# Will this change to a Trainium2 kernel pass its check?

The kernel runs 3 model parts in a row (gemma1b, dsv2, olmo1) on the 8 cores of one Trainium2 chip. It is written with Tile and Bass and kept as a source tree under src/, which a build step joins into one file. The check builds it, runs it in the instruction-level simulator with the race detector on, and compares the outputs with a reference. The source before the change passes.

## The change

~~~diff
--- a/src/common/setup.py
+++ b/src/common/setup.py
@@ -1,7 +1,7 @@
 import numpy as np
 from concourse import bass, mybir
 from src.common.arena import BF16, F32, WEIGHT, half
-from src.common.consts import ALU, EPS, FAR, GAINS, LATER, ROWS
+from src.common.consts import ALU, FAR, GAINS, LATER, LOG_EXP, ROWS
 from src.common import tables
 I32 = mybir.dt.int32
 AT = WEIGHT + 138496
@@ -24,6 +24,7 @@
     return t
 def load_first(nc, ins, c, t):
     nc.scalar.dma_start(c.ident32[:], t.tables[:, 0:128])
+    nc.scalar.preload_act_table_set(LOG_EXP)
     for name, (first, rows, _, _) in GAINS.items():
         if first < LATER:
             nc.scalar.dma_start(t.grow[first : first + rows, :], ins[name].rearrange("(r d) -> r d", d=128))
@@ -55,14 +56,9 @@
             dve.up(nc.vector.tensor_scalar(c.gain[:, at : at + count], got[:, at - first : at - first + count], added, factor, ALU.add, ALU.mult))
 def fill_first(nc, lanes, arena, c, t):
     b = arena.banks
-    uses = [c.eps, c.ident, c.ones, c.ident32, c.gain, c.cos1, c.sin1, c.cosq, c.sinq, t.grow, t.own, t.query, b[0], b[2]]
+    uses = [c.ident, c.gain, c.cos1, c.sin1, c.cosq, c.sinq, t.grow, t.own, t.query, b[0], b[2]]
     with lanes.section("setup", uses) as s:
         pe, act, dve = s.pe, s.act, s.dve
-        nc.vector.memset(c.ones[:], 1.0)
-        for i, value in enumerate(EPS):
-            nc.vector.memset(c.eps[:, i : i + 1], value)
-        ident = dve.up(nc.vector.tensor_copy(c.ident[:], c.ident32[:]))
-        nc.tensor.wait_ge(dve.sem, ident)
         rows = pe.up(nc.tensor.transpose(half(b[0])[:, 0:LATER], t.grow[:LATER, :], c.ident[:LATER, :LATER]))
         for i in range(2):
             last = nc.tensor.transpose(half(b[2])[:, 64 * i : 64 * i + 48], t.own[:48, i, :], c.ident[:48, :48])
--- a/src/common/softmax.py
+++ b/src/common/softmax.py
@@ -1,15 +1,20 @@
 from src.common.consts import ACT, ALU
 LOW = -3.0e38
-def rows(nc, s, bank, mask, masked, p, normed, st, ready, scale=1.0):
+def exps(nc, s, groups, scale=1.0):
     act, dve = s.act, s.dve
-    nc.vector.wait_ge(s.pe.sem, ready)
-    top = dve.up(nc.vector.tensor_tensor_reduce(masked, bank, mask, 1.0, LOW, ALU.add, ALU.max, st[:, 0:1]))
-    nc.vector.wait_ge(dve.sem, top)
-    top = dve.up(nc.vector.tensor_scalar(st[:, 1:2], st[:, 0:1], -scale, None, ALU.mult))
-    nc.scalar.wait_ge(dve.sem, top)
-    got = act.up(nc.scalar.activation(p, masked, ACT.Exp, bias=st[:, 1:2], scale=scale, accum_out=st[:, 2:3]))
-    nc.vector.wait_ge(act.sem, got)
-    inv = dve.up(nc.vector.reciprocal(st[:, 3:4], st[:, 2:3]))
-    nc.vector.wait_ge(dve.sem, inv)
-    return dve.up(nc.vector.tensor_scalar(normed, p, st[:, 3:4], None, ALU.mult))
+    tops = []
+    for bank, mask, masked, _, st, ready in groups:
+        nc.vector.wait_ge(s.pe.sem, ready)
+        top = dve.up(nc.vector.tensor_tensor_reduce(masked, bank, mask, 1.0, LOW, ALU.add, ALU.max, st[:, 0:1]))
+        nc.vector.wait_ge(dve.sem, top)
+        tops.append(dve.up(nc.vector.tensor_scalar(st[:, 1:2], st[:, 0:1], -scale, None, ALU.mult)))
+    counts = []
+    for (_, _, masked, p, st, _), top in zip(groups, tops):
+        nc.scalar.wait_ge(dve.sem, top)
+        counts.append(act.up(nc.scalar.activation(p, masked, ACT.Exp, bias=st[:, 1:2], scale=scale)))
+    return counts
+def sums(nc, ones, bank, weights, tiles):
+    for k in range(tiles):
+        last = nc.tensor.matmul(bank, ones[:, :], weights(k), start=k == 0, stop=k == tiles - 1)
+    return last
 
--- a/src/dsv2/mix.py
+++ b/src/dsv2/mix.py
@@ -1,16 +1,24 @@
-from src.common import ffn
+from src.common import ffn, softmax
+from src.common.consts import ALU
 from src.dsv2.config import TILES
 def run(env, m):
-    nc, lanes, c, b = env.nc, env.lanes, env.c, env.banks
-    with lanes.section("dsv2.mix", [m.v, m.pt, m.mix, m.wo, m.part, *b[:6]]) as s:
+    nc, c, b = env.nc, env.c, env.banks
+    with env.lanes.section("dsv2.mix", [m.v, m.pt, m.inv, m.mix, m.wo, m.part, c.ones, *b[:7]]) as s:
         pe, dve = s.pe, s.dve
-        ready = []
+        for h in range(2):
+            total = softmax.sums(nc, c.ones, b[6][:, 256 * h : 256 * h + 256], lambda k: m.pt[:, h, k, :], 2)
+        total = pe.up(total)
         for h in range(2):
             for k in range(2):
                 last = nc.tensor.matmul(b[h][:, :256], m.v[:, k, 128 * h : 128 * h + 128], m.pt[:, h, k, :], start=k == 0, stop=k == 1)
-            full = pe.up(last)
-            nc.vector.wait_ge(pe.sem, full)
-            ready.append(dve.up(nc.vector.tensor_copy(m.mix[:, h, :], b[h][:, :256])))
+            pe.up(last)
+        nc.vector.wait_ge(pe.sem, total)
+        inv = dve.up(nc.vector.reciprocal(m.inv[:].rearrange("p h q -> p (h q)"), b[6][:, :]))
+        nc.vector.wait_ge(dve.sem, inv)
+        ready = []
+        for h in range(2):
+            nc.vector.wait_ge(pe.sem, total + 1 + h)
+            ready.append(dve.up(nc.vector.tensor_tensor(m.mix[:, h, :], b[h][:, :256], m.inv[:, h, :], ALU.mult)))
         ffn.lower(
             nc, s, b[2:6], range(TILES), 2,
             lambda n, k: m.wo[:, k, 128 * n : 128 * n + 128],
--- a/src/dsv2/plan.py
+++ b/src/dsv2/plan.py
@@ -28,8 +28,8 @@
     "t": (A + 47008, [128, 2, 256], F32),
     "sm": (W + 146688, [128, 4, 256], F32),
     "st": (A + 53888, [128, 16], F32),
-    "p": (W + 138496, [128, 4, 256], F32),
-    "pn": (W + 142592, [128, 4, 256], BF16),
+    "p": (W + 138496, [128, 4, 256], BF16),
+    "inv": (W + 140544, [128, 2, 256], F32),
     "pt": (W + 144640, [128, 2, 2, 256], BF16),
     "part": (A + 37088, [128, 8, 16, 32], BF16),
     "sums": (A + 22848, [128, 8, 16, 32], BF16),
--- a/src/dsv2/scores.py
+++ b/src/dsv2/scores.py
@@ -2,21 +2,22 @@
 from src.common.arena import half
 def run(env, m):
     nc, lanes, c, b = env.nc, env.lanes, env.c, env.banks
-    with lanes.section("dsv2.scores", [m.q, m.kn, m.kr, m.sm, m.p, m.pn, m.pt, m.st, c.mask2, c.ident, *b[:6]]) as s:
+    with lanes.section("dsv2.scores", [m.q, m.kn, m.kr, m.sm, m.p, m.pt, m.st, c.mask2, c.ident, *b[:6]]) as s:
         pe, act, dve = s.pe, s.act, s.dve
-        full = []
+        groups = []
         for i in range(4):
             h, q = i // 2, slice(128 * (i % 2), 128 * (i % 2) + 128)
             nc.tensor.matmul(b[i][:, :256], m.q[:, h, q], m.kn[:, h, :], start=True, stop=False)
-            full.append(pe.up(nc.tensor.matmul(b[i][:, :256], m.q[:, 2, q], m.kr[:, h, :], start=False, stop=True)))
+            full = pe.up(nc.tensor.matmul(b[i][:, :256], m.q[:, 2, q], m.kr[:, h, :], start=False, stop=True))
+            groups.append((b[i][:, :256], c.mask2[:, i % 2, :], m.sm[:, i, :], m.p[:, i, :], m.st[:, 2 * i : 2 * i + 2], full))
+        counts = softmax.exps(nc, s, groups)
         for i in range(4):
             h, at = i // 2, 128 * (i % 2)
-            done = softmax.rows(nc, s, b[i][:, :256], c.mask2[:, i % 2, :], m.sm[:, i, :], m.p[:, i, :], m.pn[:, i, :], m.st[:, 4 * i : 4 * i + 4], full[i])
-            nc.tensor.wait_ge(dve.sem, done)
+            nc.tensor.wait_ge(act.sem, counts[i])
             for k in range(2):
-                last = nc.tensor.transpose(half(b[4 + h])[:, 256 * k + at : 256 * k + at + 128], m.pn[:, i, 128 * k : 128 * k + 128], c.ident[:, :])
+                last = nc.tensor.transpose(half(b[4 + h])[:, 256 * k + at : 256 * k + at + 128], m.p[:, i, 128 * k : 128 * k + 128], c.ident[:, :])
             flipped = pe.up(last)
             if i % 2:
-                nc.scalar.wait_ge(pe.sem, flipped)
-                act.up(nc.scalar.copy(m.pt[:, h, :, :].rearrange("p k q -> p (k q)"), half(b[4 + h])[:, :512]))
+                nc.vector.wait_ge(pe.sem, flipped)
+                dve.up(nc.vector.tensor_copy(m.pt[:, h, :, :].rearrange("p k q -> p (k q)"), half(b[4 + h])[:, :512]))
 
--- a/src/gemma1b/entry.py
+++ b/src/gemma1b/entry.py
@@ -1,32 +1,43 @@
 from concourse import bass
 from src.common import norms
 from src.common.arena import half
-from src.common.consts import ALU, gain
+from src.common.consts import ALU, EPS, gain
 from src.gemma1b.config import OWN, TILES, TURN
 def load(nc, ins, m, pid):
     nc.sync.dma_start(m.xo[:OWN, :], ins["gemma1b_x"].rearrange("(j c) d -> c j d", c=8)[bass.ds(pid, 1), :, :].rearrange("o j d -> (o j) d"))
-def run(env, m):
+def root(env, m):
     nc, lanes, c, b = env.nc, env.lanes, env.c, env.banks
-    with lanes.section("gemma.entry", [m.xo, m.xt, m.sq, m.xg, m.rs, m.hmine, c.ident, c.ones, c.gain, c.eps, b[6], b[7]]) as s:
+    with lanes.section("gemma.root", [m.xo, m.xt, m.sq, m.rs, c.ident, c.ident32, c.ones, c.eps, b[6], b[7]]) as s:
         pe, act, dve = s.pe, s.act, s.dve
+        nc.vector.memset(c.ones[:], 1.0)
+        for i, value in enumerate(EPS):
+            nc.vector.memset(c.eps[:, i : i + 1], value)
+        ident = dve.up(nc.vector.tensor_copy(c.ident[:], c.ident32[:]))
+        nc.tensor.wait_ge(dve.sem, ident)
         for k in range(TILES):
             last = nc.tensor.transpose(half(b[6])[:, 48 * k : 48 * k + 48], m.xo[:OWN, 128 * k : 128 * k + 128], c.ident[:OWN, :OWN])
         own = pe.up(last)
-        nc.vector.wait_ge(pe.sem, own)
-        xt = dve.up(nc.vector.tensor_copy(m.xt[:].rearrange("p n t -> p (n t)"), half(b[6])[:, 0:432]))
-        nc.scalar.wait_ge(dve.sem, xt)
-        sq = act.up(norms.squares(nc, m.sq[:], m.xt[:]))
-        nc.vector.wait_ge(dve.sem, xt)
-        xg = dve.up(nc.vector.tensor_tensor(m.xg[:], m.xt[:], norms.over_tokens(gain(c, "gemma1b_g_a"), OWN), ALU.mult))
+        flat = lambda t: t[:].rearrange("p n t -> p (n t)")
+        nc.scalar.wait_ge(pe.sem, own)
+        sq = act.up(norms.squares(nc, flat(m.sq), half(b[6])[:, 0:432]))
+        nc.vector.wait_ge(act.sem, sq)
+        dve.up(nc.vector.tensor_copy(flat(m.xt), half(b[6])[:, 0:432]))
         nc.tensor.wait_ge(act.sem, sq)
         total = pe.up(norms.total(nc, c.ones, b[7][:, :OWN], lambda k: m.sq[:, k, :], TILES))
-        root = norms.root(nc, s, m.rs[:], b[7][:, :OWN], c.eps[:, 0:1], (pe, total))
-        nc.vector.wait_ge(act.sem, root)
+        norms.root(nc, s, m.rs[:], b[7][:, :OWN], c.eps[:, 0:1], (pe, total))
+def run(env, m):
+    nc, lanes, c = env.nc, env.lanes, env.c
+    with lanes.section("gemma.entry", [m.xt, m.xg, m.rs, m.hmine, c.gain]) as s:
+        dve = s.dve
+        xg = dve.up(nc.vector.tensor_tensor(m.xg[:], m.xt[:], norms.over_tokens(gain(c, "gemma1b_g_a"), OWN), ALU.mult))
         nc.vector.wait_ge(dve.sem, xg)
         halves = lambda ap: ap.rearrange("p n (s t) -> p s n t", s=2)
         for i in range(2):
             got = dve.up(nc.vector.tensor_tensor(m.hmine[:, i, :, :], halves(m.xg[:])[:, i, :, :], norms.over_tiles(m.rs[:, TURN * i : TURN * i + TURN], TILES), ALU.mult))
         nc.vector.wait_ge(dve.sem, got)
-        copies = m.hmine[:, 0:2, :, :].rearrange("p s n t -> p (s n t)").unsqueeze(1).to_broadcast([128, 3, 432])
-        dve.up(nc.vector.tensor_copy(m.hmine[:, 2:8, :, :].rearrange("p (r s) n t -> p r (s n t)", r=3), copies))
+        nc.scalar.wait_ge(dve.sem, got)
+        pair = lambda ap: ap.rearrange("p s n t -> p (s n t)")
+        copies = pair(m.hmine[:, 0:2, :, :]).unsqueeze(1).to_broadcast([128, 2, 432])
+        dve.up(nc.vector.tensor_copy(m.hmine[:, 2:6, :, :].rearrange("p (r s) n t -> p r (s n t)", r=2), copies))
+        s.act.up(nc.scalar.copy(pair(m.hmine[:, 6:8, :, :]), pair(m.hmine[:, 0:2, :, :])))
 
--- a/src/gemma1b/mix.py
+++ b/src/gemma1b/mix.py
@@ -1,15 +1,20 @@
-from src.common import ffn
+from src.common import ffn, softmax
+from src.common.consts import ALU
 from src.gemma1b.config import QUERIES as Q, TILES
 def run(env, m):
     nc, b = env.nc, env.banks
-    with env.lanes.section("gemma.mix", [m.v, m.pt, m.mix, m.wo, m.yhead, b[0], b[1], b[3], *b[4:8]]) as s:
+    with env.lanes.section("gemma.mix", [m.v, m.pt, m.inv, m.mix, m.wo, m.yhead, env.c.ones, *b]) as s:
         ready = []
+        total = s.pe.up(softmax.sums(nc, env.c.ones, b[2][:, :Q], lambda i: m.pt[:, i, :], 3))
+        nc.vector.wait_ge(s.pe.sem, total)
+        inv = s.dve.up(nc.vector.reciprocal(m.inv[:], b[2][:, :Q]))
         for part in range(2):
             for i in range(3):
                 last = nc.tensor.matmul(b[part][:, :Q], m.v[:, i, 128 * part : 128 * part + 128], m.pt[:, i, :], start=i == 0, stop=i == 2)
             full = s.pe.up(last)
             nc.vector.wait_ge(s.pe.sem, full)
-            ready.append(s.dve.up(nc.vector.tensor_copy(m.mix[:, part, :], b[part][:, :Q])))
+            nc.vector.wait_ge(s.dve.sem, inv)
+            ready.append(s.dve.up(nc.vector.tensor_tensor(m.mix[:, part, :], b[part][:, :Q], m.inv[:], ALU.mult)))
         ffn.lower(
             nc, s, b[3:8], range(TILES), 2,
             lambda n, k: m.wo[:, k, 128 * n : 128 * n + 128],
--- a/src/gemma1b/plan.py
+++ b/src/gemma1b/plan.py
@@ -26,8 +26,8 @@
     "qrs": (A + 19008, [128, 192], F32),
     "qt": (A + 19776, [128, 2, 192], BF16),
     "sm": (A + 20544, [128, 2, 384], F32),
-    "p": (A + 23616, [128, 2, 384], F32),
-    "pn": (A + 26688, [128, 2, 384], BF16),
+    "p": (A + 23616, [128, 2, 384], BF16),
+    "inv": (A + 25152, [128, 192], F32),
     "pt": (A + 28224, [128, 3, 192], BF16),
     "st": (A + 29376, [128, 16], F32),
     "mix": (A + 29440, [128, 2, 192], BF16),
--- a/src/gemma1b/scores.py
+++ b/src/gemma1b/scores.py
@@ -4,21 +4,15 @@
 ROWS = 2 * OWN
 def run(env, m):
     nc, lanes, c, b = env.nc, env.lanes, env.c, env.banks
-    uses = [m.qt, m.kvall, m.vt, m.v, m.sm, m.p, m.pn, m.pt, m.st, c.mask1, c.ident, *b[:5]]
+    uses = [m.qt, m.kvall, m.vt, m.v, m.sm, m.p, m.pt, m.st, c.mask1, c.ident, *b[:5]]
     with lanes.section("gemma.scores", uses) as s:
         pe, act, dve = s.pe, s.act, s.dve
         ready = []
+        packed = dve.up(nc.vector.tensor_copy(m.vt[:].rearrange("p n (c t) -> p c n t", c=8), m.kvall[:, :, 2:4, :]))
         for g in range(2):
             for part in range(2):
                 last = nc.tensor.matmul(b[g][:ROWS, :384], m.qt[:, part, ROWS * g : ROWS * g + ROWS], m.kvall[:, :, part, :], start=part == 0, stop=part == 1)
-                if g + part == 0:
-                    env.stream.tick()
             ready.append(pe.up(last))
-        packed = dve.up(nc.vector.tensor_copy(m.vt[:].rearrange("p n (c t) -> p c n t", c=8), m.kvall[:, :, 2:4, :]))
-        done = []
-        for g in range(2):
-            st = m.st[:ROWS, 4 * g : 4 * g + 4]
-            done.append(softmax.rows(nc, s, b[g][:ROWS, :384], c.mask1[:ROWS, g, :], m.sm[:ROWS, g, :], m.p[:ROWS, g, :], m.pn[:ROWS, g, :], st, ready[g]))
         nc.tensor.wait_ge(dve.sem, packed)
         for i in range(3):
             for part in range(2):
@@ -26,16 +20,13 @@
         values = pe.up(last)
         nc.scalar.wait_ge(pe.sem, values)
         act.up(nc.scalar.copy(m.v[:].rearrange("p i e -> p (i e)"), half(b[4])[:, :768]))
+        groups = [(b[g][:ROWS, :384], c.mask1[:ROWS, g, :], m.sm[:ROWS, g, :], m.p[:ROWS, g, :], m.st[:ROWS, 2 * g : 2 * g + 2], ready[g]) for g in range(2)]
+        counts = softmax.exps(nc, s, groups)
         for g in range(2):
-            nc.tensor.wait_ge(dve.sem, done[g])
+            nc.tensor.wait_ge(act.sem, counts[g])
             for i in range(3):
-                last = nc.tensor.transpose(half(b[2 + g])[:, ROWS * i : ROWS * i + ROWS], m.pn[:ROWS, g, 128 * i : 128 * i + 128], c.ident[:ROWS, :ROWS])
+                last = nc.tensor.transpose(half(b[2 + g])[:, ROWS * i : ROWS * i + ROWS], m.p[:ROWS, g, 128 * i : 128 * i + 128], c.ident[:ROWS, :ROWS])
             flipped = pe.up(last)
-            dst, src = m.pt[:, :, ROWS * g : ROWS * g + ROWS], half(b[2 + g])[:, 0 : 3 * ROWS].rearrange("p (i q) -> p i q", i=3)
-            if g:
-                nc.vector.wait_ge(pe.sem, flipped)
-                dve.up(nc.vector.tensor_copy(dst, src))
-            else:
-                nc.scalar.wait_ge(pe.sem, flipped)
-                act.up(nc.scalar.copy(dst, src))
+            nc.vector.wait_ge(pe.sem, flipped)
+            dve.up(nc.vector.tensor_copy(m.pt[:, :, ROWS * g : ROWS * g + ROWS], half(b[2 + g])[:, 0 : 3 * ROWS].rearrange("p (i q) -> p i q", i=3)))
 
--- a/src/olmo1/config.py
+++ b/src/olmo1/config.py
@@ -3,6 +3,7 @@
 PAIRS = HEADS * SEQS
 SCALE = 0.088388348
 def cached(pair):
-    h, seq = divmod(pair, SEQS)
-    return seq * HEADS + h
+    h, col = divmod(pair, SEQS)
+    core, token = divmod(col, OWN)
+    return (8 * token + core) * HEADS + h
 
--- a/src/olmo1/mix.py
+++ b/src/olmo1/mix.py
@@ -1,14 +1,22 @@
 from src.common.consts import ALU
 from src.olmo1.config import PAIRS, cached
 def run(env, m):
-    nc, lanes, c, b = env.nc, env.lanes, env.c, env.banks
-    with lanes.section("olmo.mix", [m.v, m.pt, m.vt, m.t, m.mix, b[4], b[5]]) as s:
+    nc, b = env.nc, env.banks
+    with env.lanes.section("olmo.mix", [m.v, m.pt, m.vt, m.t, m.inv, m.mix, b[4], b[5]]) as s:
         pe, dve = s.pe, s.dve
         for pair in range(PAIRS):
             last = nc.tensor.matmul(b[5][:, pair : pair + 1], m.v[:, cached(pair), :], m.pt[:, pair : pair + 1], start=True, stop=True)
         full = pe.up(last)
-        t = dve.up(nc.vector.tensor_tensor(m.t[:], m.vt[:], b[4][:, :PAIRS], ALU.mult))
+        new, past = b[4][:, :PAIRS], b[4][:, 128 : 128 + PAIRS]
+        t = dve.up(nc.vector.tensor_copy(m.inv[:], new))
         nc.vector.wait_ge(dve.sem, t)
+        t = dve.up(nc.vector.tensor_tensor(m.inv[:], m.inv[:], past, ALU.add))
+        fresh = dve.up(nc.vector.tensor_tensor(m.t[:], m.vt[:], new, ALU.mult))
+        nc.vector.wait_ge(dve.sem, t)
+        inv = dve.up(nc.vector.reciprocal(m.inv[:], m.inv[:]))
         nc.vector.wait_ge(pe.sem, full)
-        dve.up(nc.vector.tensor_tensor(m.mix[:].rearrange("p h t -> p (h t)"), b[5][:, :PAIRS], m.t[:], ALU.add))
+        nc.vector.wait_ge(dve.sem, max(fresh, inv))
+        t = dve.up(nc.vector.tensor_tensor(m.t[:], m.t[:], b[5][:, :PAIRS], ALU.add))
+        nc.vector.wait_ge(dve.sem, t)
+        dve.up(nc.vector.tensor_tensor(m.mix[:].rearrange("p h t -> p (h t)"), m.t[:], m.inv[:], ALU.mult))
 
--- a/src/olmo1/output.py
+++ b/src/olmo1/output.py
@@ -4,7 +4,7 @@
 def residual(env, m):
     nc, c, b = env.nc, env.c, env.banks
     with env.lanes.section("olmo.residual", [m.res, m.resp, m.x, c.ident, b[4]]) as s:
-        packed = s.dve.up(nc.vector.tensor_copy(m.resp[:].rearrange("p n (t r) -> p r n t", r=8), m.res[:]))
+        packed = s.dve.up(nc.vector.tensor_copy(m.resp[:].rearrange("p n (r t) -> p r n t", r=8), m.res[:]))
         nc.tensor.wait_ge(s.dve.sem, packed)
         for n in range(2):
             last = nc.tensor.transpose(half(b[4])[:SEQS, 128 * n : 128 * n + 128], m.resp[:, n, :], c.ident[:, :])
@@ -23,5 +23,7 @@
 def buffer(env):
     return env.nc.dram_tensor("y2_all", [8, SEQS, 256], BF16)
 def store(env, every, out):
-    env.nc.sync.dma_start(out.rearrange("b (r n) -> r b n", r=8), every[:, :, :])
+    rows = every.rearrange("r (c j) n -> r c j n", c=8)
+    for r in range(8):
+        env.nc.sync.dma_start(out.rearrange("(j c) (r n) -> r c j n", c=8, r=8)[r], rows[r])
 
--- a/src/olmo1/plan.py
+++ b/src/olmo1/plan.py
@@ -21,8 +21,8 @@
     "prod": (A + 16736, [128, 96], F32),
     "s": (A + 17120, [128, 96], F32),
     "st": (A + 17504, [128, 16], F32),
-    "p": (A + 17568, [128, 128], F32),
-    "pn": (A + 18080, [128, 128], BF16),
+    "p": (A + 17568, [128, 128], BF16),
+    "inv": (A + 17824, [128, 96], F32),
     "pt": (A + 18336, [128, 96], BF16),
     "new": (A + 18528, [128, 128], F32),
     "t": (A + 19040, [128, 96], F32),
--- a/src/olmo1/scores.py
+++ b/src/olmo1/scores.py
@@ -1,42 +1,37 @@
+from concourse import mybir
+from src.common.arena import half
 from src.common.consts import ACT, ALU
-from src.common.arena import half
 from src.olmo1.config import PAIRS, SCALE, cached
-from concourse import mybir
-def run(env, m):
-    nc, lanes, c, b = env.nc, env.lanes, env.c, env.banks
-    uses = [m.k, m.qr, m.s, m.st, m.p, m.pn, m.pt, m.new, c.ident, c.ident32, b[0], b[1], b[2], b[3], b[4]]
-    with lanes.section("olmo.scores", uses) as s:
-        pe, act, dve = s.pe, s.act, s.dve
+def products(env, m):
+    nc, c, b = env.nc, env.c, env.banks
+    with env.lanes.section("olmo.products", [m.k, m.qr, m.s, c.ident32, b[0], b[1]]) as s:
         for pair in range(PAIRS):
             last = nc.tensor.matmul(b[0][:, pair : pair + 1], m.k[:, cached(pair), :], m.qr[:, pair : pair + 1], start=True, stop=True)
-        full = pe.up(last)
-        nc.vector.wait_ge(pe.sem, full)
-        copied = dve.up(nc.vector.tensor_copy(m.s[:], b[0][:, :PAIRS]))
-        nc.tensor.wait_ge(dve.sem, copied)
-        rows = pe.up(nc.tensor.transpose(b[1][:PAIRS, :128], m.s[:, :], c.ident32[:, :]))
+        full = s.pe.up(last)
+        nc.vector.wait_ge(s.pe.sem, full)
+        copied = s.dve.up(nc.vector.tensor_copy(m.s[:], b[0][:, :PAIRS]))
+        nc.tensor.wait_ge(s.dve.sem, copied)
+        s.pe.up(nc.tensor.transpose(b[1][:PAIRS, :128], m.s[:, :], c.ident32[:, :]))
+def weights(env, m):
+    nc, b = env.nc, env.banks
+    with env.lanes.section("olmo.weights", [m.st, m.p, m.new, b[1], b[3]]) as s:
+        act, dve = s.act, s.dve
         st = lambda i: m.st[:PAIRS, i : i + 1]
-        nc.vector.wait_ge(pe.sem, rows)
         a = dve.up(nc.vector.reduce_max(st(0), b[1][:PAIRS, :128], axis=mybir.AxisListType.X))
         nc.vector.wait_ge(dve.sem, a)
         a = dve.up(nc.vector.tensor_tensor(st(1), st(0), b[3][:PAIRS, 0:1], ALU.max))
         nc.vector.wait_ge(dve.sem, a)
         a = dve.up(nc.vector.tensor_scalar(st(2), st(1), -SCALE, None, ALU.mult))
         nc.scalar.wait_ge(dve.sem, a)
-        act.up(nc.scalar.activation(m.p[:PAIRS, :], b[1][:PAIRS, :128], ACT.Exp, bias=st(2), scale=SCALE, accum_out=st(3)))
-        e = act.up(nc.scalar.activation(st(4), b[3][:PAIRS, 0:1], ACT.Exp, bias=st(2), scale=SCALE))
-        nc.vector.wait_ge(act.sem, e)
-        a = dve.up(nc.vector.tensor_tensor(st(5), st(3), st(4), ALU.add))
-        nc.vector.wait_ge(dve.sem, a)
-        a = dve.up(nc.vector.reciprocal(st(6), st(5)))
-        nc.vector.wait_ge(dve.sem, a)
-        a = dve.up(nc.vector.tensor_scalar(m.pn[:PAIRS, :], m.p[:PAIRS, :], st(6), None, ALU.mult))
-        nc.tensor.wait_ge(dve.sem, a)
-        flipped = pe.up(nc.tensor.transpose(half(b[2])[:, :PAIRS], m.pn[:PAIRS, :], c.ident[:PAIRS, :PAIRS]))
-        nc.scalar.wait_ge(pe.sem, flipped)
-        act.up(nc.scalar.copy(m.pt[:], half(b[2])[:, :PAIRS]))
-        a = dve.up(nc.vector.tensor_tensor(st(7), st(4), st(6), ALU.mult))
-        nc.vector.wait_ge(dve.sem, a)
-        a = dve.up(nc.vector.tensor_copy(m.new[:PAIRS, :], st(7).to_broadcast([PAIRS, 128])))
-        nc.tensor.wait_ge(dve.sem, a)
-        pe.up(nc.tensor.matmul(b[4][:, :PAIRS], m.new[:PAIRS, :], c.ident32[:PAIRS, :PAIRS], start=True, stop=True))
+        act.up(nc.scalar.activation(m.p[:PAIRS, :], b[1][:PAIRS, :128], ACT.Exp, bias=st(2), scale=SCALE))
+        act.up(nc.scalar.activation(m.new[:PAIRS, :], b[3][:PAIRS, 0:1].to_broadcast([PAIRS, 128]), ACT.Exp, bias=st(2), scale=SCALE))
+def flip(env, m):
+    nc, c, b = env.nc, env.c, env.banks
+    with env.lanes.section("olmo.flip", [m.p, m.pt, m.new, c.ident, c.ident32, c.ones, b[2], b[4]]) as s:
+        flipped = s.pe.up(nc.tensor.transpose(half(b[2])[:, :PAIRS], m.p[:PAIRS, :], c.ident[:PAIRS, :PAIRS]))
+        nc.vector.wait_ge(s.pe.sem, flipped)
+        copied = s.dve.up(nc.vector.tensor_copy(m.pt[:], half(b[2])[:, :PAIRS]))
+        nc.tensor.matmul(b[4][:, :PAIRS], m.new[:PAIRS, :], c.ident32[:PAIRS, :PAIRS], start=True, stop=True)
+        nc.tensor.wait_ge(s.dve.sem, copied)
+        s.pe.up(nc.tensor.matmul(b[4][:, 128 : 128 + PAIRS], c.ones[:, :], m.pt[:, :], start=True, stop=True))
 
--- a/src/olmo1/token.py
+++ b/src/olmo1/token.py
@@ -10,7 +10,7 @@
             for h in range(HEADS):
                 at = PAIRS * (i % 2) + SEQS * h
                 for k in range(TILES):
-                    last = nc.tensor.matmul(bank[:, at : at + SEQS], w[:, k, 128 * h : 128 * h + 128], m.hall[:, :, k, :].rearrange("p c t -> p t c"), start=k == 0, stop=k == TILES - 1)
+                    last = nc.tensor.matmul(bank[:, at : at + SEQS], w[:, k, 128 * h : 128 * h + 128], m.hall[:, :, k, :], start=k == 0, stop=k == TILES - 1)
             if i:
                 full = pe.up(last)
             if i == 1:
--- a/src/schedule.py
+++ b/src/schedule.py
@@ -43,7 +43,7 @@
     with tc.manual_schedule():
         gemma_attention(env, g, d, t)
         gemma_ffn(env, g, d)
-        dsv2_attention(env, d, g)
+        dsv2_attention(env, d, g, o)
         dsv2_out(env, d, g, o)
         d_ffn.first(env, d)
         env.stream.gate()
@@ -57,9 +57,10 @@
     pid = nc.sync.partition_id()
     g_entry.load(nc, env.ins, g, pid)
     setup.load_own(nc, env.ins, env.c, t, pid)
-    stream.run(g_layer.attention_loads(env, g))
-    nc.scalar.preload_act_table_set(LOG_EXP)
+    *first, wo = g_layer.attention_loads(env, g)
+    stream.run(first)
     with Round(tc, [g.hq[:], g.kvall[:], g.ysums[:], g.hall[:]]) as r:
+        g_entry.root(env, g)
         setup.fill_first(nc, env.lanes, env.arena, env.c, t)
         g_entry.run(env, g)
         r.scatter(0, g.hmine[:])
@@ -69,6 +70,7 @@
         setup.mask(nc, env.lanes, env.c, t)
         g_queries.run(env, g)
         stream.gate()
+        stream.batch(*wo)
         stream.run(g_layer.lift_loads(env, g))
         g_scores.run(env, g)
         g_mix.run(env, g)
@@ -88,32 +90,34 @@
     stream.batch(*more["w_kv"])
     stream.batch(*more["w_q"])
     d_ffn.prepare(env, d)
-    stream.batch(d_layer.lift_loads(env, d)[0])
+    stream.batch(*d_layer.lift_loads(env, d)[:2])
     g_ffn.lower(env, g)
-def dsv2_attention(env, d, g):
+def dsv2_attention(env, d, g, o):
     nc, tc, stream = env.nc, env.tc, env.stream
     more = d_layer.lift_loads(env, d)
     with Round(tc, [g.sumsa[:], d.hall[:], d.latall[:]]) as r:
         r.scatter(0, g.parta[:])
         d_layer.pack(env, d)
         nc.scalar.preload_act_table_set(GELU)
-        g_ffn.lift_piece(env, g, 0, 6)
+        g_ffn.lift_piece(env, g, 0, 3)
         nc.scalar.preload_act_table_set(LOG_EXP)
         g_fold.run(env, g, second=False)
         stream.gate()
-        stream.batch(*more[1:3])
+        stream.batch(*more[2:4])
         d_entry.run(env, d)
         r.gather(1, d.h[:])
         d_latent.run(env, d)
         r.gather(2, d.lat[:])
         nc.scalar.preload_act_table_set(GELU)
-        g_ffn.lift_piece(env, g, 6, 7)
+        g_ffn.lift_piece(env, g, 3, 7)
         nc.scalar.preload_act_table_set(LOG_EXP)
         d_queries.run(env, d)
         stream.gate()
-        stream.batch(*more[3:])
+        stream.batch(*more[4:])
         d_ffn.prepare_lower(env, d)
         stream.batch(*d_layer.lower_loads(env, d))
+        stream.batch(*o_layer.loads(env, o)["k0"])
+        stream.batch(*o_layer.loads(env, o)["k1"])
         d_keys.run(env, d)
     d_scores.run(env, d)
     d_mix.run(env, d)
@@ -122,11 +126,12 @@
         r.scatter(0, d.part[:])
         g_ffn.lower_piece(env, g, 0, 9)
         r.scatter(2, g.partb[:])
+        o_cache.run(env, o, 0, 16)
         d_attn_out.run(env, d)
         env.stream.gate()
-        env.stream.batch(*o_layer.loads(env, o)["k0"])
+        env.stream.batch(*o_layer.loads(env, o)["qkv"][:1])
         r.gather(1, d.h[:])
-        o_cache.run(env, o, 0, 24)
+        o_cache.run(env, o, 16, 56)
         g_fold.run(env, g, second=True)
 def tail(env, g, d, o, outs, more):
     nc, tc, stream = env.nc, env.tc, env.stream
@@ -138,7 +143,6 @@
         nc.scalar.preload_act_table_set(LOG_EXP)
         d_fold.run(env, d, second=False)
         stream.gate()
-        stream.batch(*more["qkv"][1:])
         stream.batch(*more["v"])
         stream.batch(*more["wo"])
         o_entry.run(env, o, d.y1t)
@@ -151,11 +155,13 @@
         d_ffn.lift_piece(env, d, 2, 6)
         nc.scalar.preload_act_table_set(LOG_EXP)
         o_token.run(env, o)
-        o_cache.run(env, o, 24, 96)
+        o_cache.run(env, o, 56, 96)
         o_output.residual(env, o)
         d_ffn.lower_piece(env, d, 0, 16)
         r.scatter(3, d.partb[:])
-        o_scores.run(env, o)
+        o_scores.products(env, o)
+        o_scores.weights(env, o)
+        o_scores.flip(env, o)
         o_mix.run(env, o)
         r.gather(2, o.mix[:])
         d_fold.run(env, d, second=True)
~~~

## Review

The diff changes the batches of k0, k1, qkv and wo in src/schedule.py and splits the OLMo cache calls at 16 and 56. Which sections, gates and loads stand in the first 80 lines of src/schedule.py, and in which order?

~~~text
$ cat -n src/schedule.py | sed -n '1,80p'
1	import src.dsv2.attn_out as d_attn_out
2	import src.dsv2.entry as d_entry
3	import src.dsv2.ffn as d_ffn
4	import src.dsv2.fold as d_fold
5	import src.dsv2.keys as d_keys
6	import src.dsv2.latent as d_latent
7	import src.dsv2.layer as d_layer
8	import src.dsv2.mix as d_mix
9	import src.dsv2.output as d_output
10	import src.dsv2.plan as d_plan
11	import src.dsv2.queries as d_queries
12	import src.dsv2.scores as d_scores
13	import src.gemma1b.attn_out as g_attn_out
14	import src.gemma1b.entry as g_entry
15	import src.gemma1b.ffn as g_ffn
16	import src.gemma1b.fold as g_fold
17	import src.gemma1b.keys as g_keys
18	import src.gemma1b.layer as g_layer
19	import src.gemma1b.mix as g_mix
20	import src.gemma1b.output as g_output
21	import src.gemma1b.plan as g_plan
22	import src.gemma1b.queries as g_queries
23	import src.gemma1b.scores as g_scores
24	import src.olmo1.cache as o_cache
25	import src.olmo1.entry as o_entry
26	import src.olmo1.layer as o_layer
27	import src.olmo1.mix as o_mix
28	import src.olmo1.output as o_output
29	import src.olmo1.plan as o_plan
30	import src.olmo1.scores as o_scores
31	import src.olmo1.token as o_token
32	from src.common import setup
33	from src.common.consts import GELU, LOG_EXP, SILU
34	from src.common.env import Env
35	from src.common.exchange import Round, on_rank0
36	def run(tc, ins, outs, stack):
37	    nc = tc.nc
38	    env = Env(tc, ins, stack)
39	    g = env.arena.lay("gemma", g_plan.TABLE)
40	    d = env.arena.lay("dsv2", d_plan.TABLE)
41	    o = env.arena.lay("olmo", o_plan.TABLE)
42	    t = setup.place(nc, env.arena)
43	    with tc.manual_schedule():
44	        gemma_attention(env, g, d, t)
45	        gemma_ffn(env, g, d)
46	        dsv2_attention(env, d, g)
47	        dsv2_out(env, d, g, o)
48	        d_ffn.first(env, d)
49	        env.stream.gate()
50	        more = o_layer.loads(env, o)
51	        env.stream.batch(*more["k1"])
52	        env.stream.batch(*more["qkv"])
53	        tail(env, g, d, o, outs, more)
54	def gemma_attention(env, g, d, t):
55	    nc, tc, stream = env.nc, env.tc, env.stream
56	    setup.load_first(nc, env.ins, env.c, t)
57	    pid = nc.sync.partition_id()
58	    g_entry.load(nc, env.ins, g, pid)
59	    setup.load_own(nc, env.ins, env.c, t, pid)
60	    stream.run(g_layer.attention_loads(env, g))
61	    nc.scalar.preload_act_table_set(LOG_EXP)
62	    with Round(tc, [g.hq[:], g.kvall[:], g.ysums[:], g.hall[:]]) as r:
63	        setup.fill_first(nc, env.lanes, env.arena, env.c, t)
64	        g_entry.run(env, g)
65	        r.scatter(0, g.hmine[:])
66	        g_keys.run(env, g)
67	        r.gather(1, g.kvo[:])
68	        setup.load_rest(nc, env.ins, env.c, t)
69	        setup.mask(nc, env.lanes, env.c, t)
70	        g_queries.run(env, g)
71	        stream.gate()
72	        stream.run(g_layer.lift_loads(env, g))
73	        g_scores.run(env, g)
74	        g_mix.run(env, g)
75	        r.scatter(2, g.yhead[:])
76	        g_attn_out.run(env, g)
77	        stream.gate()
78	        more = d_layer.attention_loads(env, d)
79	        stream.batch(*more["w_o"], *more["w_lift"])
80	        r.gather(3, g.h2[:])
~~~

Lines 44-53 show the order: dsv2_attention, dsv2_out, d_ffn.first, a gate, then lines 51-52 batch k1 and the whole of qkv, lines the diff leaves standing, so k1 would be loaded a second time after o_cache.run(16, 56). What does src/olmo1/layer.py, imported at line 26, list under k0, k1 and qkv?

~~~text
$ grep -rnE . src/olmo1/layer.py
1:def loads(env, m):
2:    rows = lambda name: env.ins["olmo1_" + name].rearrange("(k p) n -> p k n", p=128)
3:    cache = lambda name: env.ins["olmo1_" + name].rearrange("b h s e -> s (b h) e")
4:    k, wo = cache("k_past"), rows("w_o")
5:    return {
6:        "k0": [(m.k, k[:, :48, :], m.k[:, :48, :])], "k1": [(m.k, k[:, 48:, :], m.k[:, 48:, :])],
7:        "qkv": [(m.wq, rows("w_q")), (m.wk, rows("w_k")), (m.wv, rows("w_v"))],
8:        "v": [(m.v, cache("v_past"))],
9:        "wo": [(m.wo0, wo[:, 0:8, :]), (m.wo1, wo[:, 8:16, :])],
10:    }
~~~

The same lines 24 and 50-53 make the second k1 load depend on what the cache section does with the key tile. Which lines of src/olmo1/cache.py, imported at line 24, read or write the tile that k1 fills, and for which pair ranges?

~~~text
$ grep -rnE . src/olmo1/cache.py
1:from src.common.arena import half
2:from src.olmo1.config import PAIRS
3:def run(env, m, first=0, last=PAIRS, banks=(6, 7)):
4:    nc, lanes, c, b = env.nc, env.lanes, env.c, [env.banks[i] for i in banks]
5:    with lanes.section("olmo.cache", [m.k, c.ident, *b]) as s:
6:        pe, act, dve = s.pe, s.act, s.dve
7:        freed = []
8:        for g, at in enumerate(range(first, last, 8)):
9:            bank = half(b[g % len(b)])
10:            if g >= len(b):
11:                line, count = freed[g - len(b)]
12:                nc.tensor.wait_ge(line.sem, count)
13:            for i in range(8):
14:                end = nc.tensor.transpose(bank[:, 128 * i : 128 * i + 128], m.k[:, at + i, :], c.ident[:, :])
15:            full = pe.up(end)
16:            dst = m.k[:, at : at + 8, :].rearrange("p n e -> p (n e)")
17:            if g % 2:
18:                nc.vector.wait_ge(pe.sem, full)
19:                freed.append((dve, dve.up(nc.vector.tensor_copy(dst, bank))))
20:            else:
21:                nc.scalar.wait_ge(pe.sem, full)
22:                freed.append((act, act.up(nc.scalar.copy(dst, bank))))
~~~

Layer line 6 makes k1 slots 48 to 95 and cache lines 14-22 transpose the slots in place, so slots 48 to 55 would be overwritten raw by line 51 of src/schedule.py after o_cache.run(16, 56). Where are the stream's batch, gate, tick and run defined, which may skip a repeated load or order it?

~~~text
$ grep -rnE 'def (batch|gate|tick|run|section|up|lay|place)\b|class ' src/common
src/common/arena.py:5:class Arena:
src/common/arena.py:12:    def lay(self, prefix, table):
src/common/stream.py:1:class Stream:
src/common/stream.py:7:    def tick(self):
src/common/stream.py:10:    def gate(self):
src/common/stream.py:12:    def batch(self, *loads):
src/common/stream.py:22:    def run(self, batches):
src/common/order.py:2:class Line:
src/common/order.py:5:    def up(self, ins):
src/common/order.py:9:class Section:
src/common/order.py:29:class Lanes:
src/common/order.py:34:    def section(self, name, uses):
src/common/setup.py:20:def place(nc, arena):
src/common/env.py:5:class Env:
src/common/exchange.py:4:class Round:
~~~

The stream class stands at src/common/stream.py line 1, with gate at line 10 and batch at line 12. Does batch issue each listed load again whenever it is called, and on which queue and behind which waits does the second k1 load stand?

~~~text
$ cat -n src/common/stream.py | sed -n '1,40p'
1	class Stream:
2	    DEPTH = 8
3	    def __init__(self, tc):
4	        self.tc, self.turn = tc, 0
5	        self.sems = [tc.alloc_semaphore(f"stream{i}") for i in range(self.DEPTH)]
6	        self.pace, self.ticks, self.need = tc.alloc_semaphore("pace"), 0, 0
7	    def tick(self):
8	        self.tc.nc.tensor.nop().then_inc(self.pace, 1)
9	        self.ticks += 1
10	    def gate(self):
11	        self.need = self.ticks
12	    def batch(self, *loads):
13	        sem = self.sems[self.turn % self.DEPTH]
14	        tensors = list({id(load[0]): load[0] for load in loads}.values())
15	        with self.tc.tile_critical(name=f"load{self.turn}", done={(sem, 16 * len(loads)): [t[:] for t in tensors]}):
16	            if self.need:
17	                self.tc.nc.sync.wait_ge(self.pace, self.need)
18	                self.need = 0
19	            for tensor, source, *dst in loads:
20	                self.tc.nc.sync.dma_start(dst[0] if dst else tensor[:], source).then_inc(sem, 16)
21	        self.turn += 1
22	    def run(self, batches):
23	        for loads in batches:
24	            self.batch(*loads)
25	def pieces(tensor, source, cuts, dst=None):
26	    dst = tensor[:] if dst is None else dst
27	    edges = [0, *cuts, source.shape[1]]
28	    return [(tensor, source[:, a:z, :], dst[:, a:z, :]) for a, z in zip(edges, edges[1:])]
~~~

Cache line 5 wraps its accesses in a section, whose definition the last grep placed in src/common/order.py lines 9 and 34. What does a section emit for the tiles in its list, and can it order the cache copies against the load that follows?

~~~text
$ cat -n src/common/order.py | sed -n '1,60p'
1	ENGINES = ("pe", "act", "dve", "pool")
2	class Line:
3	    def __init__(self, sem):
4	        self.sem, self.n = sem, 0
5	    def up(self, ins):
6	        ins.then_inc(self.sem, 1)
7	        self.n += 1
8	        return self.n
9	class Section:
10	    def __init__(self, tc, name, sems, uses):
11	        self.tc, self.name, self.uses, self.done = tc, name, list(uses), {}
12	        self.lines = {e: Line(sems[e]) for e in ENGINES}
13	        self.early = set()
14	    def __enter__(self):
15	        self.pe, self.act, self.dve, self.pool = (self.lines[e] for e in ENGINES)
16	        self.ctx = self.tc.tile_critical(name=self.name, done=self.done)
17	        self.ctx.__enter__()
18	        return self
19	    def free(self, line, count, *tensors):
20	        self.done.setdefault((line.sem, count), []).extend(t[:] for t in tensors)
21	        self.early |= {id(t) for t in tensors}
22	    def __exit__(self, *exc):
23	        if exc[0] is None:
24	            last = [t[:] for t in self.uses if id(t) not in self.early]
25	            for line in self.lines.values():
26	                if line.n:
27	                    self.done.setdefault((line.sem, line.n), []).extend(last)
28	        return self.ctx.__exit__(*exc)
29	class Lanes:
30	    RING = 4
31	    def __init__(self, tc):
32	        self.tc, self.turn = tc, 0
33	        self.sets = [{e: tc.alloc_semaphore(f"lane_{e}{i}") for e in ENGINES} for i in range(self.RING)]
34	    def section(self, name, uses):
35	        sems = self.sets[self.turn % self.RING]
36	        self.turn += 1
37	        return Section(self.tc, name, sems, uses)
~~~

Loading k0, k1 and the first qkv entry earlier may place them beside live tiles. At which offsets does src/olmo1/plan.py, changed in the diff, place the key, wq and weight tiles?

~~~text
$ cat -n src/olmo1/plan.py | sed -n '1,50p'
1	from src.common.arena import BF16, F32, WEIGHT as W, WORK as A
2	TABLE = {
3	    "k": (W + 71232, [128, 96, 128], BF16),
4	    "v": (W + 46656, [128, 96, 128], BF16),
5	    "wq": (W + 95808, [128, 16, 256], BF16),
6	    "wk": (W + 104000, [128, 16, 256], BF16),
7	    "wv": (W + 138496, [128, 16, 256], BF16),
8	    "wo0": (W + 112192, [128, 8, 256], BF16),
9	    "wo1": (W + 146688, [128, 8, 256], BF16),
10	    "mean": (A + 11520, [128, 6], F32),
11	    "cen": (A + 11552, [128, 16, 6], F32),
12	    "cg": (A + 11936, [128, 16, 6], F32),
13	    "sq": (A + 12320, [128, 16, 6], BF16),
14	    "rs": (A + 12512, [128, 8], F32),
15	    "h": (A + 12544, [128, 16, 6], BF16),
16	    "hall": (A + 13280, [128, 8, 16, 6], BF16),
17	    "qk": (A + 14816, [128, 192], BF16),
18	    "turned": (A + 15200, [128, 192], F32),
19	    "qr": (A + 15968, [128, 192], BF16),
20	    "vt": (A + 16352, [128, 96], F32),
21	    "prod": (A + 16736, [128, 96], F32),
22	    "s": (A + 17120, [128, 96], F32),
23	    "st": (A + 17504, [128, 16], F32),
24	    "p": (A + 17568, [128, 128], F32),
25	    "pn": (A + 18080, [128, 128], BF16),
26	    "pt": (A + 18336, [128, 96], BF16),
27	    "new": (A + 18528, [128, 128], F32),
28	    "t": (A + 19040, [128, 96], F32),
29	    "mix": (A + 19424, [128, 2, 48], BF16),
30	    "mixall": (A + 52256, [128, 8, 2, 48], BF16),
31	    "res": (A + 30400, [128, 8, 2, 6], BF16),
32	    "resp": (A + 30592, [128, 2, 48], BF16),
33	    "x": (A + 30784, [128, 256], BF16),
34	    "y": (A + 31296, [128, 256], BF16),
35	}
~~~

The new k0 and k1 loads run in dsv2_attention before d_keys.run. Which bytes does src/dsv2/plan.py, also in the diff, give the tiles that are still live there, and do they meet the key tile's bytes?

~~~text
$ cat -n src/dsv2/plan.py | sed -n '1,60p'
1	from src.common.arena import BF16, F32, WEIGHT as W, WORK as A
2	TABLE = {
3	    "wkv": (W + 69312, [128, 16, 576], BF16),
4	    "wq": (W + 87744, [128, 16, 384], BF16),
5	    "wqr": (W + 100032, [128, 16, 128], BF16),
6	    "lift": (W + 104128, [128, 4, 512], BF16),
7	    "wo": (W + 108224, [128, 2, 2048], BF16),
8	    "gate": (W + 116416, [128, 11040], BF16),
9	    "up": (W, [128, 11040], BF16),
10	    "down": (W + 22080, [128, 6, 2048], BF16),
11	    "wkr": (A + 25152, [128, 16, 128], BF16),
12	    "hall": (W + 138496, [128, 8, 16, 32], BF16),
13	    "xg": (A + 13280, [128, 16, 32], F32),
14	    "sq": (A + 15328, [128, 16, 32], BF16),
15	    "lv": (A + 13280, [128, 4, 256], BF16),
16	    "h": (A + 16352, [128, 16, 32], BF16),
17	    "rs": (A + 17376, [128, 32], F32),
18	    "lat": (A + 17504, [128, 5, 32], BF16),
19	    "latg": (A + 17824, [128, 4, 32], F32),
20	    "lsq": (A + 18336, [128, 4, 32], BF16),
21	    "lrs": (A + 18592, [128, 32], F32),
22	    "mix": (A + 18720, [128, 2, 256], BF16),
23	    "latall": (A + 29920, [128, 8, 5, 32], BF16),
24	    "q": (A + 32480, [128, 3, 256], BF16),
25	    "kn": (A + 34016, [128, 2, 256], BF16),
26	    "kr": (A + 35040, [128, 2, 256], BF16),
27	    "v": (A + 36064, [128, 2, 256], BF16),
28	    "t": (A + 47008, [128, 2, 256], F32),
29	    "sm": (W + 146688, [128, 4, 256], F32),
30	    "st": (A + 53888, [128, 16], F32),
31	    "p": (W + 138496, [128, 4, 256], F32),
32	    "pn": (W + 142592, [128, 4, 256], BF16),
33	    "pt": (W + 144640, [128, 2, 2, 256], BF16),
34	    "part": (A + 37088, [128, 8, 16, 32], BF16),
35	    "sums": (A + 22848, [128, 8, 16, 32], BF16),
36	    "x1": (A + 32480, [128, 16, 32], F32),
37	    "hall2": (A + 3328, [128, 8, 16, 32], BF16),
38	    "act": (A + 34560, [128, 3, 208], F32),
39	    "hida": (A + 19744, [128, 6, 48], BF16),
40	    "hidb": (A, [128, 6, 208], BF16),
41	    "parta": (A + 23232, [128, 8, 16, 6], BF16),
42	    "sumsa": (A + 24768, [128, 8, 16, 6], BF16),
43	    "partb": (A + 37920, [128, 8, 16, 26], BF16),
44	    "sumsb": (A + 44576, [128, 8, 16, 26], BF16),
45	    "y1t": (A + 51232, [128, 16, 32], BF16),
46	    "nat": (A + 37088, [128, 2048], BF16),
47	}
~~~

Batch lines 12-21 skip nothing, so a repeated list is loaded again; section lines 22-27 only declare tiles and counts to tile_critical. Key bytes W+71232 to W+95808 meet DSV2 wkv and wq. Open hazards: order of shared bytes, removed ticks, semaphore reuse. What do the docs say tile_critical orders by itself?

~~~text
$ grep -rnE 'tile_critical|done=|manual_schedule|overlap' docs
(library or docs, not printed)
~~~

The docs grep pointed to docs/trainium-docs/programming-models/02-tile.md lines 118-160: Tile does not order the instructions of one body against each other, the values in done= are counted from the section's entry, and this core's increment of a listed semaphore is held until the count of the section before is reached. Do overlapping placed tensors get ordered at the edges, and which waits stay with the kernel?

~~~text
$ cat -n docs/trainium-docs/programming-models/02-tile.md | sed -n '138,178p'
(library or docs, not printed)
~~~

Lines 49-53 of src/schedule.py hand on to tail, and the diff's tail runs o_cache.run(56, 96). Do the remaining pre-change lines hold any later load of the key tile or other cache call that would restore slots 48 to 55?

~~~text
$ cat -n src/schedule.py | sed -n '80,159p'
80	        r.gather(3, g.h2[:])
81	        setup.fill_rest(nc, env.lanes, env.arena, env.c, t)
82	def gemma_ffn(env, g, d):
83	    stream = env.stream
84	    g_ffn.lift(env, g)
85	    stream.gate()
86	    stream.run(g_layer.lower_loads(env, g))
87	    more = d_layer.attention_loads(env, d)
88	    stream.batch(*more["w_kv"])
89	    stream.batch(*more["w_q"])
90	    d_ffn.prepare(env, d)
91	    stream.batch(d_layer.lift_loads(env, d)[0])
92	    g_ffn.lower(env, g)
93	def dsv2_attention(env, d, g):
94	    nc, tc, stream = env.nc, env.tc, env.stream
95	    more = d_layer.lift_loads(env, d)
96	    with Round(tc, [g.sumsa[:], d.hall[:], d.latall[:]]) as r:
97	        r.scatter(0, g.parta[:])
98	        d_layer.pack(env, d)
99	        nc.scalar.preload_act_table_set(GELU)
100	        g_ffn.lift_piece(env, g, 0, 6)
101	        nc.scalar.preload_act_table_set(LOG_EXP)
102	        g_fold.run(env, g, second=False)
103	        stream.gate()
104	        stream.batch(*more[1:3])
105	        d_entry.run(env, d)
106	        r.gather(1, d.h[:])
107	        d_latent.run(env, d)
108	        r.gather(2, d.lat[:])
109	        nc.scalar.preload_act_table_set(GELU)
110	        g_ffn.lift_piece(env, g, 6, 7)
111	        nc.scalar.preload_act_table_set(LOG_EXP)
112	        d_queries.run(env, d)
113	        stream.gate()
114	        stream.batch(*more[3:])
115	        d_ffn.prepare_lower(env, d)
116	        stream.batch(*d_layer.lower_loads(env, d))
117	        d_keys.run(env, d)
118	    d_scores.run(env, d)
119	    d_mix.run(env, d)
120	def dsv2_out(env, d, g, o):
121	    with Round(env.tc, [d.sums[:], d.hall2[:], g.sumsb[:]]) as r:
122	        r.scatter(0, d.part[:])
123	        g_ffn.lower_piece(env, g, 0, 9)
124	        r.scatter(2, g.partb[:])
125	        d_attn_out.run(env, d)
126	        env.stream.gate()
127	        env.stream.batch(*o_layer.loads(env, o)["k0"])
128	        r.gather(1, d.h[:])
129	        o_cache.run(env, o, 0, 24)
130	        g_fold.run(env, g, second=True)
131	def tail(env, g, d, o, outs, more):
132	    nc, tc, stream = env.nc, env.tc, env.stream
133	    y0, y1, y2 = g_output.buffer(env), d_output.buffer(env), o_output.buffer(env)
134	    with Round(tc, [d.sumsa[:], o.hall[:], o.mixall[:], d.sumsb[:], o.res[:], y0[:], y1[:], y2[:]]) as r:
135	        r.scatter(0, d.parta[:])
136	        nc.scalar.preload_act_table_set(SILU)
137	        d_ffn.lift_piece(env, d, 0, 2)
138	        nc.scalar.preload_act_table_set(LOG_EXP)
139	        d_fold.run(env, d, second=False)
140	        stream.gate()
141	        stream.batch(*more["qkv"][1:])
142	        stream.batch(*more["v"])
143	        stream.batch(*more["wo"])
144	        o_entry.run(env, o, d.y1t)
145	        r.gather(1, o.h[:])
146	        r.scatter(4, d.y1t[:, :, 0:6].rearrange("p (s n) t -> p s n t", s=8))
147	        g_output.rows(env, g)
148	        r.to_rank0(5, g.nat[:48, :])
149	        on_rank0(tc, lambda: g_output.store(env, y0, outs[0]))
150	        nc.scalar.preload_act_table_set(SILU)
151	        d_ffn.lift_piece(env, d, 2, 6)
152	        nc.scalar.preload_act_table_set(LOG_EXP)
153	        o_token.run(env, o)
154	        o_cache.run(env, o, 24, 96)
155	        o_output.residual(env, o)
156	        d_ffn.lower_piece(env, d, 0, 16)
157	        r.scatter(3, d.partb[:])
158	        o_scores.run(env, o)
159	        o_mix.run(env, o)
~~~

Stream lines 7-18 let a gate record the tick count and the next batch wait for it on nc.sync, and the diff drops the tick of src/gemma1b/scores.py. Which ticks, key-tile uses, o_cache calls and tables that place bytes under W+71232 to W+95808 stand in all of src/?

~~~text
$ grep -rnE 'stream\.tick\(|m\.k[,[]|o_cache|\(W \+ (5|6|7|8|9)[0-9]{4},|"(gate|up|down|lift|wo)": \(W|o_layer\.loads' src
src/olmo1/layer.py:6:        "k0": [(m.k, k[:, :48, :], m.k[:, :48, :])], "k1": [(m.k, k[:, 48:, :], m.k[:, 48:, :])],
src/olmo1/plan.py:3:    "k": (W + 71232, [128, 96, 128], BF16),
src/olmo1/plan.py:5:    "wq": (W + 95808, [128, 16, 256], BF16),
src/olmo1/cache.py:5:    with lanes.section("olmo.cache", [m.k, c.ident, *b]) as s:
src/olmo1/cache.py:14:                end = nc.tensor.transpose(bank[:, 128 * i : 128 * i + 128], m.k[:, at + i, :], c.ident[:, :])
src/olmo1/cache.py:16:            dst = m.k[:, at : at + 8, :].rearrange("p n e -> p (n e)")
src/olmo1/scores.py:7:    uses = [m.k, m.qr, m.s, m.st, m.p, m.pn, m.pt, m.new, c.ident, c.ident32, b[0], b[1], b[2], b[3], b[4]]
src/olmo1/scores.py:11:            last = nc.tensor.matmul(b[0][:, pair : pair + 1], m.k[:, cached(pair), :], m.qr[:, pair : pair + 1], start=True, stop=True)
src/gemma1b/queries.py:13:                    env.stream.tick()
src/gemma1b/plan.py:6:    "wo": (W + 13824, [128, 2, 1152], BF16),
src/gemma1b/plan.py:7:    "gate": (W + 22080, [128, 9, 864], BF16),
src/gemma1b/plan.py:8:    "up": (W + 37632, [128, 9, 864], BF16),
src/gemma1b/plan.py:9:    "down": (W + 53184, [128, 7, 1152], BF16),
src/gemma1b/scores.py:15:                    env.stream.tick()
src/gemma1b/attn_out.py:14:                    env.stream.tick()
src/schedule.py:24:import src.olmo1.cache as o_cache
src/schedule.py:50:        more = o_layer.loads(env, o)
src/schedule.py:127:        env.stream.batch(*o_layer.loads(env, o)["k0"])
src/schedule.py:129:        o_cache.run(env, o, 0, 24)
src/schedule.py:154:        o_cache.run(env, o, 24, 96)
src/dsv2/queries.py:13:                    env.stream.tick()
src/dsv2/plan.py:3:    "wkv": (W + 69312, [128, 16, 576], BF16),
src/dsv2/plan.py:4:    "wq": (W + 87744, [128, 16, 384], BF16),
src/dsv2/plan.py:6:    "lift": (W + 104128, [128, 4, 512], BF16),
src/dsv2/plan.py:7:    "wo": (W + 108224, [128, 2, 2048], BF16),
src/dsv2/plan.py:8:    "gate": (W + 116416, [128, 11040], BF16),
src/dsv2/plan.py:9:    "up": (W, [128, 11040], BF16),
src/dsv2/plan.py:10:    "down": (W + 22080, [128, 6, 2048], BF16),
~~~

The printed lines of src/schedule.py hold no later restoring step: lines 51-52 load k1 and the first qkv entry a second time, the diff leaves them, and o_cache.run(56, 96) starts above slot 55. By docs line 153, with done= an instruction in a body is held for earlier work on its own tensors, and, provided the listed values are true, code behind the body waits for the value of a listed tile if it depends on how the body used that tile. Inner orders of the rewritten softmax, mix and entry sections and PSUM layout stay unread. Does the check report wrong values?

## Verdict

1. The change loads k0 and k1 in dsv2_attention, transposes cache slots 0-15 and 16-55 in dsv2_out, and leaves 56-95 to tail. 2. The old order loaded k0, transposed 0-23, loaded k1 at src/schedule.py line 51, then transposed 24-95, so no slot of k1 was transposed before its load. 3. The diff has no hunk over lines 50-52, so run still batches k1 after o_cache.run(16, 56). src/common/stream.py lines 12-21 skip no repeated load, and layer.py line 6 makes k1 slots 48 to 95. 4. src/olmo1/cache.py lines 14-22 transpose in place, in groups of eight: 16, 24, 32, 40, 48. Slots 48-55 are transposed, then overwritten raw; tail transposes 56-95. The products section multiplies all cached slots, so eight are untransposed: wrong OLMo scores, finite. 5. Race on that rewrite: cache.py line 5 and the batch list m.k, and by the Tile page later code that depends on a body's use of a listed tile is held for the listed value, if that value is true; closed. 6. Shared bytes of k with DSV2 wkv and wq: the alias rule of the Tile page orders them at section edges if alloc_sbuf_tensor_at placed them under different names; likely closed, as arena.py was not read. 7. Removed Gemma tick: the gate asks for ticks already issued; so no count is left unmet. 8. Lane and stream semaphore reuse: by the Tile page this core's increment of a semaphore listed in done= is held until the count of the section before is reached; likely closed. 9. Left open, weighed lower: inner waits of rewritten sections and the reordered tokens.

Forecast: wrong values.

## The check

~~~text
tile_stack_gemma1b_dsv2_olmo1.py: 49 modules, 1533 lines
Relative error of output 0 in the simulator: 4.996e-03
Relative error of output 1 in the simulator: 6.588e-03
Relative error of output 2 in the simulator: 9.140e-02
E   AssertionError: relative error 9.140070e-02 > 2e-2 in output 2
E   assert 0.0914007046428739 < 0.02
1 failed
~~~

## Finding the cause

Output 2 misses its limit at 9.140e-02, while outputs 0 and 1 are at 4.996e-03 and 6.588e-03, which fits an OLMo-side fault. Where in the changed src/ do the loads of the key and qkv tiles and the cache calls now stand?

~~~text
$ grep -rnE 'o_cache\.run|o_layer\.loads|more\["|d_ffn\.first|tail\(' src/schedule.py
48:        d_ffn.first(env, d)
50:        more = o_layer.loads(env, o)
51:        env.stream.batch(*more["k1"])
52:        env.stream.batch(*more["qkv"])
53:        tail(env, g, d, o, outs, more)
81:        stream.batch(*more["w_o"], *more["w_lift"])
90:    stream.batch(*more["w_kv"])
91:    stream.batch(*more["w_q"])
119:        stream.batch(*o_layer.loads(env, o)["k0"])
120:        stream.batch(*o_layer.loads(env, o)["k1"])
129:        o_cache.run(env, o, 0, 16)
132:        env.stream.batch(*o_layer.loads(env, o)["qkv"][:1])
134:        o_cache.run(env, o, 16, 56)
136:def tail(env, g, d, o, outs, more):
146:        stream.batch(*more["v"])
147:        stream.batch(*more["wo"])
158:        o_cache.run(env, o, 56, 96)
~~~

The same error could also come from the new pair order in src/olmo1/config.py and token.py. Which lines of the changed src/olmo1 use the pair, sequence and core indices, so that the new order can be followed to the stored output?

~~~text
$ grep -rnE 'SEQS|OWN|PAIRS|cached|rearrange|divmod|token' src/olmo1
src/olmo1/mix.py:2:from src.olmo1.config import PAIRS, cached
src/olmo1/mix.py:7:        for pair in range(PAIRS):
src/olmo1/mix.py:8:            last = nc.tensor.matmul(b[5][:, pair : pair + 1], m.v[:, cached(pair), :], m.pt[:, pair : pair + 1], start=True, stop=True)
src/olmo1/mix.py:10:        new, past = b[4][:, :PAIRS], b[4][:, 128 : 128 + PAIRS]
src/olmo1/mix.py:19:        t = dve.up(nc.vector.tensor_tensor(m.t[:], m.t[:], b[5][:, :PAIRS], ALU.add))
src/olmo1/mix.py:21:        dve.up(nc.vector.tensor_tensor(m.mix[:].rearrange("p h t -> p (h t)"), m.t[:], m.inv[:], ALU.mult))
src/olmo1/config.py:1:WIDTH, TILES, OWN, SEQS = 2048, 16, 6, 48
src/olmo1/config.py:3:PAIRS = HEADS * SEQS
src/olmo1/config.py:5:def cached(pair):
src/olmo1/config.py:6:    h, col = divmod(pair, SEQS)
src/olmo1/config.py:7:    core, token = divmod(col, OWN)
src/olmo1/config.py:8:    return (8 * token + core) * HEADS + h
src/olmo1/output.py:3:from src.olmo1.config import SEQS
src/olmo1/output.py:7:        packed = s.dve.up(nc.vector.tensor_copy(m.resp[:].rearrange("p n (r t) -> p r n t", r=8), m.res[:]))
src/olmo1/output.py:10:            last = nc.tensor.transpose(half(b[4])[:SEQS, 128 * n : 128 * n + 128], m.resp[:, n, :], c.ident[:, :])
src/olmo1/output.py:13:        s.dve.up(nc.vector.tensor_copy(m.x[:SEQS, :], half(b[4])[:SEQS, :256]))
src/olmo1/output.py:19:                last = nc.tensor.matmul(b[6][:SEQS, :256], m.mixall[:, r, h, :], (m.wo0, m.wo1)[r // 4][:, 2 * (r % 4) + h, :], start=r + h == 0, stop=r + h == 8)
src/olmo1/output.py:22:        s.dve.up(nc.vector.tensor_tensor(m.y[:SEQS, :], b[6][:SEQS, :256], m.x[:SEQS, :], ALU.add))
src/olmo1/output.py:24:    return env.nc.dram_tensor("y2_all", [8, SEQS, 256], BF16)
src/olmo1/output.py:26:    rows = every.rearrange("r (c j) n -> r c j n", c=8)
src/olmo1/output.py:28:        env.nc.sync.dma_start(out.rearrange("(j c) (r n) -> r c j n", c=8, r=8)[r], rows[r])
src/olmo1/layer.py:2:    rows = lambda name: env.ins["olmo1_" + name].rearrange("(k p) n -> p k n", p=128)
src/olmo1/layer.py:3:    cache = lambda name: env.ins["olmo1_" + name].rearrange("b h s e -> s (b h) e")
src/olmo1/cache.py:2:from src.olmo1.config import PAIRS
src/olmo1/cache.py:3:def run(env, m, first=0, last=PAIRS, banks=(6, 7)):
src/olmo1/cache.py:16:            dst = m.k[:, at : at + 8, :].rearrange("p n e -> p (n e)")
src/olmo1/scores.py:4:from src.olmo1.config import PAIRS, SCALE, cached
src/olmo1/scores.py:8:        for pair in range(PAIRS):
src/olmo1/scores.py:9:            last = nc.tensor.matmul(b[0][:, pair : pair + 1], m.k[:, cached(pair), :], m.qr[:, pair : pair + 1], start=True, stop=True)
src/olmo1/scores.py:12:        copied = s.dve.up(nc.vector.tensor_copy(m.s[:], b[0][:, :PAIRS]))
src/olmo1/scores.py:14:        s.pe.up(nc.tensor.transpose(b[1][:PAIRS, :128], m.s[:, :], c.ident32[:, :]))
src/olmo1/scores.py:19:        st = lambda i: m.st[:PAIRS, i : i + 1]
src/olmo1/scores.py:20:        a = dve.up(nc.vector.reduce_max(st(0), b[1][:PAIRS, :128], axis=mybir.AxisListType.X))
src/olmo1/scores.py:22:        a = dve.up(nc.vector.tensor_tensor(st(1), st(0), b[3][:PAIRS, 0:1], ALU.max))
src/olmo1/scores.py:26:        act.up(nc.scalar.activation(m.p[:PAIRS, :], b[1][:PAIRS, :128], ACT.Exp, bias=st(2), scale=SCALE))
src/olmo1/scores.py:27:        act.up(nc.scalar.activation(m.new[:PAIRS, :], b[3][:PAIRS, 0:1].to_broadcast([PAIRS, 128]), ACT.Exp, bias=st(2), scale=SCALE))
src/olmo1/scores.py:31:        flipped = s.pe.up(nc.tensor.transpose(half(b[2])[:, :PAIRS], m.p[:PAIRS, :], c.ident[:PAIRS, :PAIRS]))
src/olmo1/scores.py:33:        copied = s.dve.up(nc.vector.tensor_copy(m.pt[:], half(b[2])[:, :PAIRS]))
src/olmo1/scores.py:34:        nc.tensor.matmul(b[4][:, :PAIRS], m.new[:PAIRS, :], c.ident32[:PAIRS, :PAIRS], start=True, stop=True)
src/olmo1/scores.py:36:        s.pe.up(nc.tensor.matmul(b[4][:, 128 : 128 + PAIRS], c.ones[:, :], m.pt[:, :], start=True, stop=True))
(59 lines in all)
~~~

The cache calls now stand at lines 129, 134 and 158 and k1 is batched at lines 120 and 51. The printed pair order agrees: cached(pair) maps core-major columns to slot (8 * token + core) * HEADS + h, and output.py packs r before t. Does output 2 fall under its limit without the later k1 load?

The message names output 2 with relative error 9.140e-02 against 2e-2. The change loads k1 at src/schedule.py line 120 and transposes slots 16 to 55 in place at line 134, but leaves the old k1 load at line 51. That load runs after dsv2_out and writes slots 48 to 95 raw again (src/olmo1/layer.py line 6). The tail call o_cache.run(56, 96) at line 158 transposes slots 56 to 95, so slots 48 to 55 stay untransposed. src/olmo1/scores.py line 9 multiplies them as if transposed, which gives eight pairs wrong scores. The widened call at line 134 sets it off, since the old call ended with slot 23 and line 51 was then the first load of those slots.

~~~diff
--- a/src/schedule.py
+++ b/src/schedule.py
@@ -48,7 +48,6 @@
         d_ffn.first(env, d)
         env.stream.gate()
         more = o_layer.loads(env, o)
-        env.stream.batch(*more["k1"])
         env.stream.batch(*more["qkv"])
         tail(env, g, d, o, outs, more)
 def gemma_attention(env, g, d, t):
~~~

The check likely passes: with k1 loaded once at line 120, each of slots 0 to 95 is transposed once, and output 2 likely falls below 2e-2. Outputs 0 and 1 likely keep errors near 5.0e-03 and 6.6e-03.

~~~text
tile_stack_gemma1b_dsv2_olmo1.py: 49 modules, 1532 lines
Relative error of output 0 in the simulator: 4.996e-03
Relative error of output 1 in the simulator: 6.588e-03
Relative error of output 2 in the simulator: 7.414e-03
1 passed
~~~

## Why

The change makes `src/schedule.py` load `k1`, slots 48 to 95 of the OLMo tile `m.k`, in `dsv2_attention`, and transpose slots 16 to 55 in `dsv2_out`. `src/olmo1/cache.py` transposes in place. The old `k1` load in `run`, which the diff left standing, then wrote slots 48 to 95 untransposed again, and the tail call started at 56, so slots 48 to 55 stayed raw for `src/olmo1/scores.py`. Output 2 missed its limit at 9.140e-02. Deleting that load line alone brought it to 7.414e-03, and the check passed; the slot numbers follow from the code.

In the source before the change and in the version that passed, each slot of `m.k` was loaded before its in-place transpose and not loaded again afterwards; in the failing version slots 48 to 55 were loaded again after theirs.

Read before the verdict: src/schedule.py:1-80, src/common/stream.py:1-40, src/common/order.py:1-60, src/olmo1/plan.py:1-50, src/dsv2/plan.py:1-60, docs/trainium-docs/programming-models/02-tile.md:138-178, src/schedule.py:80-159.
